# Will this change to a Trainium2 kernel pass its check?

The kernel runs 3 model parts in a row (dino, conformer, roberta) on the 8 cores of one Trainium2 chip. It is written with Tile and Bass and kept as a source tree under src/, which a build step joins into one file. The check builds it, runs it in the instruction-level simulator with the race detector on, and compares the outputs with a reference. The source before the change passes.

## The change

~~~diff
--- a/src/conformer/mlp_2.py
+++ b/src/conformer/mlp_2.py
@@ -6,7 +6,7 @@
 from src.conformer.mlp import Mlp
 from src.conformer.norm import keep_warm, turn_of
 from src.conformer.traffic import hand_over, send_part, share_tokens
-def mlp_2(c, next_x, beside, late):
+def mlp_2(c, next_x, beside):
     nc = c.nc
     with c.areas["mlp"] as c.ph:
         mlp = Mlp(c, "f2", c.f2up, c.f2down, "b_f2up")
@@ -19,7 +19,6 @@
         vectors = spread_output_vectors(c)
         nc.vector.tensor_scalar(mlp.hid[0], mlp.hid[0], 0.5, None, ALU.mult)
         beside("up")
-        sources = late.send("late", "sent")
         mlp.up_slots_alone((1, 2, 3))
         c.f2up.end()
         beside("down")
@@ -33,7 +32,7 @@
         c.f2down.end()
         keep_warm(c, 9)
         final_rows(c, mlp.moments, x_of, *vectors, next_x)
-        c.exchange.sent("sent", [*(t[:] for t in c.edges), *mlp.parts, c.h[0][:], *sources], block=True)
+        c.exchange.sent("sent", [*(t[:] for t in c.edges), *mlp.parts, c.h[0][:]], block=True)
     for name in ("parameters", "keep", "work", "rows", "singles", "doubles"):
         c.areas[name].end()
 def spread_output_vectors(c):
--- a/src/dino/late.py
+++ b/src/dino/late.py
@@ -26,10 +26,13 @@
         for item, bank, _ in self.settled:
             keep_rows(self.k, item, turned_of(bank), on_act)
         self.settled = []
-    def send(self, sem, sent):
+    def end(self):
         assert not self.todo and not self.open and not self.settled, "there are tiles left"
-        return rows_home(self.k, sem, sent)
-    def end(self):
         self.k.areas["hidden"].end()
         self.lease.end()
+def send_rows(k, sem, sent):
+    k.sources = rows_home(k, sem, sent)
+def rows_sent(k, sent):
+    k.exchange.sent(sent, k.sources, block=True)
+    k.areas["rows"].end()
 
--- a/src/dino/plan.py
+++ b/src/dino/plan.py
@@ -13,7 +13,8 @@
     Area("exps", 12),
     Area("exact", 22),
     Area("mlp", 7),
-    Area("hidden", 32, whole=True),
+    Area("hidden", 26, whole=True),
+    Area("rows", 6, whole=True),
     Area("ln2", 6),
     Area("gates", 4, bufs=3),
     Area("down", 1, bufs=3),
@@ -127,5 +128,6 @@
         self.x2h = hidden.tile([P, 2, KH, TL], F32, "x2h")
         self.down_cols = hidden.tile([P, 2, KH], F32, "down_cols")
         runs = enumerate((KN, KH - KN))
-        self.rows = {(s, i): hidden.tile([TG, G, n * P], BF16, f"rows{s}{i}") for i, n in runs for s in range(2)}
+        to = self.areas["rows"]
+        self.rows = {(s, i): to.tile([TG, G, n * P], BF16, f"rows{s}{i}") for i, n in runs for s in range(2)}
 
--- a/src/roberta/stages.py
+++ b/src/roberta/stages.py
@@ -38,8 +38,7 @@
     steps.ffn.up(1, range(15, 16))
     steps("exp dnB0 dnB1 dnB2 dnB3 fuB0 ftA0 feA0 feA1 feA2 feA3 ftA1 ftA2 feA4@a feA5@a feA6@a feA7@a")
     steps("dnB20 dnB21 dnB22 dnB23 fuB2 dnB30 dnB31 dnB32 dnB33")
-def last_ffn(k, steps, beside):
-    beside()
+def last_ffn(k, steps):
     steps("rA aB0 aB1 gB@p nB0 nB1")
     steps("dnA0 dnA1 dnA2 dnA3 fuA0 tB0 eB0 eB1 eB2 eB3 tB1 tB2 eB4 eB5 eB6 eB7")
     steps("dnA10 dnA11 dnA12 dnA13 fuA1")
@@ -59,7 +58,7 @@
         last.add(i, *of_piece)
     last.share()
     last.finish()
-def layers(k, input_home, beside):
+def layers(k, beside_ffn):
     k.banks = BankQueue(k.arena.psum, FIRST_BANKS)
     steps = None
     for layer in range(NL):
@@ -70,11 +69,10 @@
             k.banks.order()
             after_B, after_A = ("w18", "w18x5") if layer == 1 else ("w18", "w14x6")
             steps(ATTENTION.format(after_A=after_A, after_B=after_B))
-        if layer == 0:
-            input_home()
+        beside_ffn(layer)
         if layer < NL - 1:
             ffn(k, steps, layer)
         else:
-            last_ffn(k, steps, beside)
+            last_ffn(k, steps)
     k.exchange.sent(HOME_SENT, [k.x_in[:, 0, :], *(t[:] for t in k.fin.values())], block=True)
 
--- a/src/schedule.py
+++ b/src/schedule.py
@@ -12,7 +12,7 @@
 from src.dino.attention import attend
 from src.dino.down import mlp_down
 from src.dino.gate_up import rest_of_hidden
-from src.dino.late import LateTiles
+from src.dino.late import LateTiles, rows_sent, send_rows
 from src.dino.ln2 import oproj_ln2_gate_up
 from src.dino.plan import Dino
 from src.dino.start import ln1_and_qk
@@ -81,8 +81,8 @@
         recv = [*(t[:] for t in self.roberta.recv), self.roberta.landing[:], self.roberta.home.landed]
         open_late(c, self.dino.home, self.roberta.x_in, recv, AGAIN, OWN)
         convolution(c, late)
-        mlp_2(c, self.roberta.x_in, self.beside_mlp_2, late)
         late.end()
+        mlp_2(c, self.roberta.x_in, self.beside_mlp_2)
         self.backlog.add(self.dino.home)
         self.backlog.add(c.home)
     def beside_mlp_2(self, what):
@@ -92,5 +92,13 @@
         elif what == "down":
             self.stream.upto(self.roberta.w[0, "w_v"], depth=EASY)
     def run_roberta(self):
-        layers(self.roberta, lambda: send_home(self.conformer, self.roberta.x_in), self.backlog.rest)
+        layers(self.roberta, self.beside_ffn)
+    def beside_ffn(self, layer):
+        if layer == 0:
+            send_home(self.conformer, self.roberta.x_in)
+            send_rows(self.dino, "late", "sent")
+        elif layer == 1:
+            rows_sent(self.dino, "sent")
+        else:
+            self.backlog.rest()
 
~~~

## Review

The diff moves rows_home from mlp_2 to RoBERTa's layer 0 and waits on "sent" in layer 1. Taken from the names in the diff: where are rows_home, send_home, the sent calls, the semaphores "late" and "sent", and the areas "hidden" and "rows" set or used?

~~~text
$ grep -rnE 'rows_home|send_home|\.sent\(|def sent|HOME_SENT|"late"|"sent"|"hidden"|"rows"|beside_mlp_2' src
src/dino/down.py:61:    k.exchange.sent("handed", [k.rows[side, 0][:] for side in range(2)], block=True)
src/dino/traffic.py:67:def rows_home(k, sem, sent):
src/dino/plan.py:16:    Area("hidden", 32, whole=True),
src/dino/plan.py:20:    Area("late", 1, bufs=2),
src/dino/plan.py:122:        mlp, hidden = self.areas["mlp"], self.areas["hidden"]
src/dino/late.py:5:from src.dino.traffic import rows_home
src/dino/late.py:8:        self.k, self.todo, self.lease = k, list(LATE), k.areas["late"]
src/dino/late.py:31:        return rows_home(self.k, sem, sent)
src/dino/late.py:33:        self.k.areas["hidden"].end()
src/dino/ln1.py:11:        rows = lease.tile([P, D], BF16, "rows", bufs=2)
src/schedule.py:11:from src.conformer.traffic import open_early, open_late, send_home
src/schedule.py:84:        mlp_2(c, self.roberta.x_in, self.beside_mlp_2, late)
src/schedule.py:88:    def beside_mlp_2(self, what):
src/schedule.py:95:        layers(self.roberta, lambda: send_home(self.conformer, self.roberta.x_in), self.backlog.rest)
src/common/home.py:4:HOME_SENT = "home_sent"
src/common/home.py:11:    def transfer(self, sem, copies, part=lambda landed: landed, engines=ALL, sent=HOME_SENT):
src/common/exchange.py:104:    def sent(self, name, srcs, block=False):
src/roberta/stages.py:2:from src.common.home import HOME_SENT
src/roberta/stages.py:79:    k.exchange.sent(HOME_SENT, [k.x_in[:, 0, :], *(t[:] for t in k.fin.values())], block=True)
src/roberta/traffic.py:2:from src.common.home import HOME_SENT
src/roberta/traffic.py:28:    k.exchange.sent(done, [u])
src/roberta/traffic.py:49:    k.exchange.go(Transfer(f"home1{i}", sends, acquire=[landed], engines=HALVES, sent=HOME_SENT))
src/roberta/steps.py:26:        if token == "rows":
src/conformer/norm.py:25:    rows = c.areas["rows"].tile([P, D], BF16, f"rows_{name}", tag="rows")
src/conformer/traffic.py:2:from src.common.home import HOME_SENT
src/conformer/traffic.py:22:    c.exchange.open(shared, [*both, "sent", HOME_SENT, "out", "late", *own])
src/conformer/traffic.py:26:    c.exchange.go(*(Transfer.across(f"f2_h{j}", j, (c.h[j][:], c.h[0][:]), sent="sent") for j in (1, 2, 3)))
src/conformer/traffic.py:62:    c.exchange.go(Transfer(f"halo{g}", sends, acquire=[recv[:]], engines=HALF, sent="sent"))
src/conformer/traffic.py:65:    c.exchange.go(Transfer.across(f"x{i}", 1, (next_x[:, 1, cols], next_x[:, 0, cols]), sent=HOME_SENT))
src/conformer/traffic.py:66:def send_home(c, next_x):
src/conformer/mlp_1.py:74:        late.multiply(c.acc2("late")[:, 0:512])
src/conformer/mlp_1.py:78:        c.exchange.sent("p_sent", mlp.parts, block=True)
src/conformer/mlp_2.py:22:        sources = late.send("late", "sent")
src/conformer/mlp_2.py:26:        send = lambda j: lambda half, src: send_part(c, "f2", j, half, src, "sent")
src/conformer/mlp_2.py:36:        c.exchange.sent("sent", [*(t[:] for t in c.edges), *mlp.parts, c.h[0][:], *sources], block=True)
src/conformer/mlp_2.py:37:    for name in ("parameters", "keep", "work", "rows", "singles", "doubles"):
src/conformer/plan.py:13:    Area("rows", 4, bufs=2),
src/conformer/attention.py:173:            c.exchange.sent("q_sent", [sends[0][:]], block=True)
src/conformer/attention.py:182:        c.exchange.sent("mix_sent", [c.mixed[:]], block=True)
~~~

The grep showed rows_home at src/dino/traffic.py:67 and one blocking wait on the name "sent", at src/conformer/mlp_2.py:36; the diff adds a second one on that name in layer 1. From the definition at src/common/exchange.py:104: how does a wait compute its count, and what does a semaphore do between its waits?

~~~text
$ cat -n src/common/exchange.py | sed -n '45,122p'
45	        return sum(self.engine_count(a, copy) for a in range(CORES) for copy in self.table[a] if copy[0] == rank)
46	    def leaving(self, rank):
47	        return sum(self.engine_count(rank, copy) for copy in self.table[rank])
48	    @staticmethod
49	    def engine_count(rank, copy):
50	        return bin(REACH[rank, copy[0]] & copy[3]).count("1")
51	class Exchange:
52	    def __init__(self, tc, stack):
53	        self.tc, self.nc = tc, tc.nc
54	        self.stack = stack.enter_context(contextlib.ExitStack())
55	        self.sems, self.leaving = {}, {}
56	    def open(self, shared, sems):
57	        assert not any(map(any, self.leaving.values())), "sends whose sources nobody has waited for"
58	        sems = [names if isinstance(names, tuple) else (names,) for names in sems]
59	        assert len(set(sum(sems, ()))) == len(sum(sems, ()))
60	        self.stack.close()
61	        block = self.tc.collective(
62	            replica_groups=GROUPS, shared_outs=shared, sems=len(sems), alternate_barrier_sems=True
63	        )
64	        self.cc = self.stack.enter_context(block)
65	        self.sems = {name: sem for names, sem in zip(sems, self.cc.sems, strict=True) for name in names}
66	        self.leaving = {}
67	    def arms(self, *engines):
68	        for arm in self.tc.SwitchCoreId(list(engines), n=NODE):
69	            yield arm, arm.logical % CORES
70	    def go(self, *transfers, announce=True):
71	        uneven = [t for t in transfers if announce and len(set(t.counts)) > 1]
72	        for arm, rank in self.arms(ENG.Pool):
73	            for t in transfers:
74	                for copy in t.table[rank]:
75	                    self._send(arm, *copy, t)
76	            for t in uneven:
77	                if t.counts[rank]:
78	                    self.cc.wait_entry_barrier(synchronizes=[])
79	                    self._arrival(t, t.counts[rank])
80	        for t in transfers:
81	            if t.sent:
82	                left = self.leaving.setdefault(t.sent, [0] * CORES)
83	                for rank in range(CORES):
84	                    left[rank] += t.leaving(rank)
85	            if announce and t not in uneven:
86	                self._arrival(t, t.counts[0])
87	    def _send(self, arm, to, dst, src, engines, transfer):
88	        pa = core_of_rank(arm, to)
89	        self.cc.remote_dma(
90	            dst,
91	            src,
92	            remote_sem=self.sems[transfer.sem],
93	            pid=pa.pnc,
94	            routing_id=pa.rid,
95	            dma_engine_mask=engine_mask(arm, to) & engines,
96	            local_sem=self.sems[transfer.sent] if transfer.sent else None,
97	        )
98	    def _arrival(self, transfer, count):
99	        self.cc.wait_inc(self.sems[transfer.sem], count, acquire=transfer.acquire)
100	    def arrived(self, *transfers):
101	        counts = [sum(t.counts[rank] for t in transfers) for rank in range(CORES)]
102	        assert len({t.sem for t in transfers}) == 1 and len(set(counts)) == 1, counts
103	        self._arrival(transfers[0], counts[0])
104	    def sent(self, name, srcs, block=False):
105	        counts = self.leaving.pop(name)
106	        wait = lambda n: self.cc.wait_inc(self.sems[name], n, acquire_for_writing=srcs, block_collective=block)
107	        if len(set(counts)) == 1:
108	            return wait(counts[0])
109	        for _, rank in self.arms(ENG.Pool):
110	            if counts[rank]:
111	                wait(counts[rank])
112	    def all_to_all(self, sem, dst, src, pattern):
113	        inc = self.cc.remote_dma_broadcast_einops(dst, src, remote_sem=self.sems[sem], rearrange=pattern)
114	        self.cc.wait_inc(self.sems[sem], inc, acquire=[dst])
~~~

The same grep showed "sent" and "late" opened at src/conformer/traffic.py:22 and send_home at line 66. Which names are opened there, on which shared set and at what point, and which transfers count on "sent"?

~~~text
$ cat -n src/conformer/traffic.py | sed -n '1,75p'
1	from src.common.exchange import HALF, Transfer
2	from src.common.home import HOME_SENT
3	from src.common.names import CORES, P, tile_of
4	from src.conformer.config import HALO_TILES, HANDED
5	_PARTS = tuple(f"p{j}{half}" for j in (1, 2, 3) for half in range(2))
6	QUERY_STEPS = ((0,), (1,), (2, 3), (4, 5, 6, 7))
7	EARLY = (
8	    *(f"f1_{t}" for t in _PARTS), ("p_sent", "q_sent", "mix_sent"), *(f"q{i}" for i in range(len(QUERY_STEPS))),
9	    "k", "v", *(f"mix{s}" for s in range(1, CORES)),
10	)
11	LATE = (
12	    *(f"f2_h{j}" for j in (1, 2, 3)), *(f"f2_{t}" for t in _PARTS), *(f"halo{g}" for g in range(len(HALO_TILES))),
13	    *(f"x{i}" for i in range(len(HANDED))),
14	)
15	def open_early(c):
16	    recv = [t[:] for t in (c.q_recv, c.k_recv, c.v_recv, c.mix_recv, *c.part.values())]
17	    c.exchange.open(recv, EARLY)
18	def open_late(c, late_home, next_x, next_recv, again, own):
19	    recv = [t[:] for t in (*c.halo_recv, *c.h[1:], *c.part.values())]
20	    both = [*zip(LATE, again), *LATE[len(again) :]]
21	    shared = [*recv, next_x[:, 1, :], *next_recv, c.home.landed, late_home.landed]
22	    c.exchange.open(shared, [*both, "sent", HOME_SENT, "out", "late", *own])
23	def slot(j):
24	    return (j + 1) % CORES
25	def share_tokens(c):
26	    c.exchange.go(*(Transfer.across(f"f2_h{j}", j, (c.h[j][:], c.h[0][:]), sent="sent") for j in (1, 2, 3)))
27	def send_part(c, name, j, half, src, sent):
28	    c.exchange.go(Transfer.across(f"{name}_p{j}{half}", j, (c.part[j][:, half, :], src), sent=sent))
29	GROUP_SLOTS = ((1, 2, 3), (2, 1, 3))
30	def send_group(c, i, half, src):
31	    now = []
32	    for j in sorted({slots[i] for slots in GROUP_SLOTS}):
33	        theirs = lambda rank, j=j: GROUP_SLOTS[rank // 2 % 2][i] == j
34	        sends = lambda rank, j=j, theirs=theirs: [(rank ^ j, c.part[j][:, half, :], src)] if theirs(rank) else []
35	        now.append(Transfer(f"f1_p{j}{half}", sends, sent="p_sent"))
36	        c.groups.setdefault((j, half), []).append(now[-1])
37	    c.exchange.go(*now, announce=False)
38	def groups_arrived(c):
39	    for transfers in c.groups.values():
40	        c.exchange.arrived(*transfers)
41	def all_to_all(c, name, dst, src):
42	    c.exchange.all_to_all(name, dst, src, "R p S n -> S p R n")
43	def send_queries(c, src):
44	    def group(i, steps):
45	        to = lambda rank, j: (rank - slot(j)) % CORES
46	        sends = lambda rank: [(to(rank, j), c.q_recv[:, slot(j), :], src[:, to(rank, j), :]) for j in steps]
47	        return Transfer(f"q{i}", sends, engines=HALF, sent="q_sent")
48	    c.exchange.go(*(group(i, steps) for i, steps in enumerate(QUERY_STEPS)))
49	def send_mix(c, j, src):
50	    s = CORES - j
51	    sends = lambda rank: [((rank + j) % CORES, c.mix_recv[:, s, :], src)]
52	    c.exchange.go(Transfer(f"mix{s}", sends, engines=HALF, sent="mix_sent"))
53	def send_halo(c, g):
54	    recv, src, shape = c.halo_recv[g], c.edges[g], c.edges[g].shape
55	    zeros = c.consts.zeros[:, 0 : shape[2] * shape[3]].rearrange("p (a b) -> p a b", b=shape[3])
56	    def sends(rank):
57	        left, right, tile = src[:, 0, :, :], src[:, 1, :, :], tile_of(rank)
58	        first, last = tile == 0, tile == CORES - 1
59	        to_left = (rank, recv[:, 0, :, :], zeros) if first else (tile_of(tile - 1), recv[:, 1, :, :], left)
60	        to_right = (rank, recv[:, 1, :, :], zeros) if last else (tile_of(tile + 1), recv[:, 0, :, :], right)
61	        return [to_left, to_right]
62	    c.exchange.go(Transfer(f"halo{g}", sends, acquire=[recv[:]], engines=HALF, sent="sent"))
63	def hand_over(c, next_x, i):
64	    cols = slice(*HANDED[i])
65	    c.exchange.go(Transfer.across(f"x{i}", 1, (next_x[:, 1, cols], next_x[:, 0, cols]), sent=HOME_SENT))
66	def send_home(c, next_x):
67	    rows = lambda rank: slice(P * tile_of(rank), P * (tile_of(rank) + 1))
68	    home = lambda landed, rank: [(0, landed[rows(rank), :], next_x[:, 0, :])]
69	    c.exchange.go(c.home.transfer("out", home))
~~~

The same grep showed rows_home defined at src/dino/traffic.py:67. What does it send, from which tiles, with which acquire list, and what does it return as sources?

~~~text
$ cat -n src/dino/traffic.py | sed -n '1,80p'
1	from src.common.exchange import QUARTER, Transfer
2	from src.common.names import CORES, DIE, P, round_of, tile_of
3	from src.dino.config import G, KH, KN, NC, NEXT_D, NEXT_T, TG, TL, output_tile
4	from src.dino.plan import FPC, HANDED, NFC
5	ATTENTION = (*(f"h{c}" for c in range(NC)), "gotA", "gotB")
6	MLP = (
7	    "ln2_0", "ln2_1", *(f"hid{c}" for c in range(NFC)), "x2", "handed",
8	    *(f"next{m0}{side}" for m0, _, side in HANDED),
9	)
10	def open_attention(k):
11	    k.exchange.open([k.h[:], k.gotA[:], k.gotB[:]], ATTENTION)
12	def open_mlp(k, next_in):
13	    k.next_x, k.handed = next_in.rounds, {}
14	    k.exchange.open([k.h2all[:], k.hid_got[:], k.x2h[:], *next_in.buffers], MLP)
15	def to_pair(k, sem, *copies, **how):
16	    k.exchange.go(Transfer.across(sem, 1, *copies, **how))
17	def exchange_heads(k):
18	    pattern = "R p (S t) -> S p R t"
19	    k.exchange.all_to_all("gotA", k.gotA[:], k.mixA[:], pattern)
20	    k.exchange.all_to_all("gotB", k.gotB[0 : P // 2], k.mixB[:], pattern)
21	    for tok in (slice(0, TG), slice(TG, TL)):
22	        last = k.nc.vector.tensor_copy(k.gotB[P // 2 : P, 0::2, tok], k.gotB[0 : P // 2, 1::2, tok])
23	    return last
24	def send_hidden(k, c):
25	    f = slice(c * FPC, (c + 1) * FPC)
26	    to_pair(k, f"hid{c}", *((k.hid_got[:, side, f, :], k.hid[c][:, side, :, :]) for side in range(2)))
27	def output_runs(side):
28	    return (0, KN, KN * side), (KN, KH - KN, 2 * KN + (KH - KN) * side)
29	def send_residual(k):
30	    def run(i):
31	        m, n, _ = output_runs(0)[i]
32	        first = lambda rank: output_runs(1 - rank % 2)[i][2]
33	        to = lambda rank: k.x2h[:, rank % 2, m : m + n]
34	        return to, lambda rank: k.x2[:, first(rank) : first(rank) + n, :]
35	    to_pair(k, "x2", run(0), run(1), acquire=[k.x2h[:]])
36	def first_run(rank, side):
37	    return 8 * side + G * (rank // 2)
38	HALVED = (8, 9)
39	def pieces(first):
40	    out = []
41	    for g in range(G):
42	        start = (first + g) * TG
43	        at, end = start, min(start + TG, NEXT_T)
44	        while at < end:
45	            most = TG // 2 if first + g in HALVED else TG
46	            stop = min(end, (at // P + 1) * P, at + most)
47	            out.append((at // P, at % P, stop - at, g, at - start))
48	            at = stop
49	    return out
50	def hand_over(k, c):
51	    m0, n, side = HANDED[c]
52	    rows = k.rows[side, 0]
53	    def sends(rank):
54	        col, out = output_tile(m0, rank % 2) * P, []
55	        for tile, row, count, g, at in pieces(first_run(rank, side)):
56	            src = rows[at : at + count, g, m0 * P : (m0 + n) * P]
57	            for reader in (tile_of(tile) ^ j for j in range(DIE)):
58	                x = k.next_x[round_of(reader, tile)]
59	                out.append((reader, x[row : row + count, col : col + n * P], src))
60	        return out
61	    cols = [slice(lo + m0 * P, lo + (m0 + n) * P) for lo in range(0, NEXT_D, KN * P)]
62	    there = [x[:, c] for x in k.next_x[2 * side :] for c in cols]
63	    t = k.handed[m0, side] = Transfer(f"next{m0}{side}", sends, there, engines=QUARTER, sent="handed")
64	    k.exchange.go(t, announce=False)
65	def arrived(k, m0, side):
66	    k.exchange.arrived(k.handed[m0, side])
67	def rows_home(k, sem, sent):
68	    def copies(landed, rank):
69	        runs, out = landed.rearrange("(s p) n -> p s n", p=TG), []
70	        for side in range(2):
71	            at = first_run(rank, side)
72	            for i, (m, n, _) in enumerate(output_runs(0)):
73	                col = output_tile(m, rank % 2) * P
74	                out.append((0, runs[:, at : at + G, col : col + n * P], k.rows[side, i][:]))
75	        return out
76	    k.exchange.go(k.home.transfer(sem, copies, sent=sent))
77	    return [t[:] for t in k.rows.values()]
~~~

Hazards from these files and the diff: a second count on "sent" after the wait in mlp_2; backlog work on landed rows before "late" is sent; bytes of area "rows" now alive longer; a Pool block in layer 1. In src/schedule.py of the diff: when are homes queued and drained?

~~~text
$ cat -n src/schedule.py | sed -n '28,97p'
28	            schedule.run_dino()
29	            schedule.run_conformer()
30	            schedule.run_roberta()
31	class Schedule:
32	    def __init__(self, prog, ins, outs):
33	        self.prog, self.ins, self.outs = prog, ins, outs
34	        self.stream, self.backlog = prog.stream, prog.backlog
35	    def run_dino(self):
36	        k = self.dino = Dino(self.prog, self.ins[0], self.outs[0])
37	        k.place_attention()
38	        open_attention(k)
39	        ln1_and_qk(k)
40	        attend(k)
41	        k.place_mlp()
42	        x_in = Input(self.prog)
43	        open_mlp(k, x_in)
44	        oproj_ln2_gate_up(k)
45	        for engine in (self.prog.nc.scalar, self.prog.nc.tensor):
46	            self.prog.read_sides(engine)
47	        rest_of_hidden(k)
48	        self.conformer = Conformer(self.prog, self.ins[1], self.outs[1], x_in)
49	        self.conformer.place()
50	        self.conformer.make_constants()
51	        self.stream.upto(self.conformer.f1up, behind=k.hidden_done, depth=BRISK)
52	        self.stream.upto(self.conformer.last_vector, depth=EASY)
53	        mlp_down(k, self.beside_down, self.ahead_of_last_rows)
54	        self.late = LateTiles(k)
55	    def beside_down(self, i):
56	        c = self.conformer
57	        if i == 4:
58	            self.prog.preload(ACTF.Sqrt)
59	        elif i == 5:
60	            c.inputs = InputMoments(c)
61	            arrived(self.dino, 0, 0)
62	            c.inputs.count(0, 0, 1)
63	        elif i == 6:
64	            arrived(self.dino, 2, 0)
65	            c.inputs.root(0)
66	        elif i == 7:
67	            self.first = round_turn(c, 0, c.inputs.end(0))
68	    def ahead_of_last_rows(self):
69	        c = self.conformer
70	        c.turn_block(0)
71	        for k in (0, 4):
72	            self.first.turn(range(k, k + 4))
73	    def run_conformer(self):
74	        c, late = self.conformer, self.late
75	        for m0 in (0, 2):
76	            arrived(self.dino, m0, 1)
77	        open_early(c)
78	        mlp_1(c, self.first, late)
79	        attention(c, late)
80	        self.roberta = Roberta(self.prog, self.ins[2], self.outs[2])
81	        recv = [*(t[:] for t in self.roberta.recv), self.roberta.landing[:], self.roberta.home.landed]
82	        open_late(c, self.dino.home, self.roberta.x_in, recv, AGAIN, OWN)
83	        convolution(c, late)
84	        mlp_2(c, self.roberta.x_in, self.beside_mlp_2, late)
85	        late.end()
86	        self.backlog.add(self.dino.home)
87	        self.backlog.add(c.home)
88	    def beside_mlp_2(self, what):
89	        if what == "up":
90	            self.stream.upto(self.roberta.w[0, "w_q"], depth=EASY)
91	            prepare(self.roberta)
92	        elif what == "down":
93	            self.stream.upto(self.roberta.w[0, "w_v"], depth=EASY)
94	    def run_roberta(self):
95	        layers(self.roberta, lambda: send_home(self.conformer, self.roberta.x_in), self.backlog.rest)
~~~

The printed transfer code goes through home.transfer and the current exchange, whose open asserts at line 57. From the names in src/schedule.py's hunk and exchange.py: what does home transfer do, what does the backlog do with a home, and where is an exchange opened or closed?

~~~text
$ grep -rnE 'backlog|Backlog|exchange\.open|open_late|open_mlp|landed|\.drain|\.rest\(|def (rest|add|upto)|\.home\b|beside_ffn|beside\(' src
src/dino/down.py:57:                beside(i)
src/dino/sidejobs.py:46:                    nc.vector.drain()
src/dino/sidejobs.py:48:                    nc.vector.drain()
src/dino/traffic.py:11:    k.exchange.open([k.h[:], k.gotA[:], k.gotB[:]], ATTENTION)
src/dino/traffic.py:12:def open_mlp(k, next_in):
src/dino/traffic.py:14:    k.exchange.open([k.h2all[:], k.hid_got[:], k.x2h[:], *next_in.buffers], MLP)
src/dino/traffic.py:68:    def copies(landed, rank):
src/dino/traffic.py:69:        runs, out = landed.rearrange("(s p) n -> p s n", p=TG), []
src/dino/traffic.py:76:    k.exchange.go(k.home.transfer(sem, copies, sent=sent))
src/dino/ln2.py:19:    def add(self, slots):
src/dino/attention.py:43:            nc.vector.drain()
src/dino/attention.py:46:        def add(mix, exact):
src/dino/attention.py:55:            nc.vector.drain()
src/dino/attention.py:62:            nc.vector.drain()
src/dino/gate_up.py:54:def rest_of_hidden(k):
src/schedule.py:11:from src.conformer.traffic import open_early, open_late, send_home
src/schedule.py:19:from src.dino.traffic import arrived, open_attention, open_mlp
src/schedule.py:34:        self.stream, self.backlog = prog.stream, prog.backlog
src/schedule.py:43:        open_mlp(k, x_in)
src/schedule.py:81:        recv = [*(t[:] for t in self.roberta.recv), self.roberta.landing[:], self.roberta.home.landed]
src/schedule.py:82:        open_late(c, self.dino.home, self.roberta.x_in, recv, AGAIN, OWN)
src/schedule.py:86:        self.backlog.add(self.dino.home)
src/schedule.py:87:        self.backlog.add(c.home)
src/schedule.py:95:        layers(self.roberta, lambda: send_home(self.conformer, self.roberta.x_in), self.backlog.rest)
src/common/home.py:9:        self.landed = exchange.nc.dram_tensor(f"{layer}_landed", list(out.shape), BF16)[:, :]
src/common/home.py:11:    def transfer(self, sem, copies, part=lambda landed: landed, engines=ALL, sent=HOME_SENT):
src/common/home.py:12:        sends = lambda rank: copies(self.landed, rank)
src/common/home.py:13:        return Transfer(sem, sends, acquire=[part(self.landed)], engines=engines, sent=sent)
src/common/home.py:16:            for dst, src in copies(self.landed, rank):
src/common/home.py:24:        return engine.dma_start(out=view(self.out), in_=view(self.landed) if src is None else src)
src/common/home.py:25:class Backlog:
src/common/home.py:28:    def add(self, home, rows=128):
src/common/home.py:31:    def rest(self):
src/common/stream.py:61:    def upto(self, weight, behind=None, depth=RING):
src/common/order.py:12:    def add(self, inst):
src/common/matmul.py:6:def add_rows(nc, out, ident, rows, first=False, last=False):
src/common/matmul.py:28:    def rest(self, ks, js):
src/common/matmul.py:43:def add_bias(nc, out, in_, bias, on_act):
src/common/program.py:4:from src.common.home import Backlog, Home
src/common/program.py:14:        self.backlog = Backlog(self.exchange)
(66 lines in all)
~~~

exchange.py:99 and 106 showed that the waits for arrivals and for sent sources go through wait_inc, with acquire_for_writing and block_collective for "sent". Where in lib/ is wait_inc defined, and with it block_collective, to see which engine waits and how the count is taken?

~~~text
$ grep -rnE 'def wait_inc|block_collective|acquire_for_writing' lib/concourse
(library or docs, not printed)
~~~

The diff splits "hidden" of 32 into 26 and "rows" of 6, both with whole=True. Which file defines Area and places areas?

~~~text
$ grep -rnE 'class Area|whole|Area\(|areas|class Arena|arena\b.*=|def (end|place|lease)' src
src/dino/down.py:30:    with k.areas["down"] as lease, k.areas["rows_ps"] as turned_ps:
src/dino/down.py:31:        ps = k.areas["down_ps"]
src/dino/down.py:63:    k.areas["mlp"].end()
src/dino/down.py:64:    k.areas["keep"].end()
src/dino/sidejobs.py:37:        self.run(lambda: k.vec.turn(bank, k.consts.ident), lambda: k.vec.store(k.areas["keep"]))
src/dino/units.py:70:            whole = -(-n // UB)
src/dino/units.py:71:    return low, high, whole
src/dino/start.py:15:        k.areas["ln1"] as lease,
src/dino/start.py:16:        k.areas["turned_ps"] as turn_ps,
src/dino/start.py:17:        k.areas["qk_ps"] as qk_ps,
src/dino/start.py:24:    k.areas["x_in"].end()
src/dino/start.py:120:        k.areas["x_in"].end(*(tag for tag in k.areas["x_in"].rings if tag.startswith("xt")))
src/dino/ln2.py:77:    lease = k.areas["ln2"]
src/dino/ln2.py:79:    bank = lambda i: k.areas["mlp_ps"].tile([P, 512], F32, f"b{i}")
src/dino/guard.py:9:    nc, keep = k.nc, k.areas["keep"]
src/dino/plan.py:9:    Area("keep", 13, whole=True),
src/dino/plan.py:10:    Area("x_in", 23),
src/dino/plan.py:11:    Area("ln1", 14),
src/dino/plan.py:12:    Area("attention", 74),
src/dino/plan.py:13:    Area("exps", 12),
src/dino/plan.py:14:    Area("exact", 22),
src/dino/plan.py:15:    Area("mlp", 7),
src/dino/plan.py:16:    Area("hidden", 32, whole=True),
src/dino/plan.py:17:    Area("ln2", 6),
src/dino/plan.py:18:    Area("gates", 4, bufs=3),
src/dino/plan.py:19:    Area("down", 1, bufs=3),
src/dino/plan.py:20:    Area("late", 1, bufs=2),
src/dino/plan.py:21:    Area("turned_ps", banks=2),
src/dino/plan.py:22:    Area("qk_ps", banks=6, bufs=2),
src/dino/plan.py:23:    Area("attention_ps", banks=8),
src/dino/plan.py:24:    Area("mlp_ps", banks=8),
src/dino/plan.py:25:    Area("down_ps", banks=5, bufs=5),
src/dino/plan.py:26:    Area("rows_ps", banks=2, bufs=2),
src/dino/plan.py:41:        x_in, ins, keep = self.areas["x_in"], self.ins, self.areas["keep"]
src/dino/plan.py:99:    def place_attention(self):
src/dino/plan.py:100:        keep, att = self.areas["keep"], self.areas["attention"]
src/dino/plan.py:121:    def place_mlp(self):
src/dino/plan.py:122:        mlp, hidden = self.areas["mlp"], self.areas["hidden"]
src/dino/attention.py:84:    whole = n_pair + head2_blocks()[2]
src/dino/attention.py:122:            if u == whole:
(169 lines in all)
~~~

The lines showed that both homes join the backlog at src/schedule.py:86-87, which with the change comes before "late" is sent, while the reads wait for a drain not yet shown; arena lines were cut off. From Area in the plan hunk and the layer branches in the schedule hunk: which file defines areas, and what are NL, OWN and AGAIN?

~~~text
$ grep -rnE '\bNL\b.*=|class (Area|Arena|Areas|Lease)|whole[:=] ?(bool|False)|^(OWN|AGAIN|KN|KH|KN, KH|G|TG|TL|NFC|FPC)\b.*=|exchange\.open\(|backlog\.|done\b.*sent|"sent"' src
src/dino/traffic.py:11:    k.exchange.open([k.h[:], k.gotA[:], k.gotB[:]], ATTENTION)
src/dino/traffic.py:14:    k.exchange.open([k.h2all[:], k.hid_got[:], k.x2h[:], *next_in.buffers], MLP)
src/dino/config.py:11:TL = T // CORES
src/dino/config.py:12:G = 2
src/dino/config.py:13:TG = TL // G
src/dino/config.py:16:KH = KT // 2
src/dino/config.py:23:KN = NEXT_D // P // 2
src/dino/plan.py:29:NFC = FH // FC
src/dino/plan.py:30:FPC = FC // P
src/schedule.py:86:        self.backlog.add(self.dino.home)
src/schedule.py:87:        self.backlog.add(c.home)
src/schedule.py:95:        layers(self.roberta, lambda: send_home(self.conformer, self.roberta.x_in), self.backlog.rest)
src/common/arena.py:48:class Arena:
src/common/arena.py:55:class Area:
src/common/arena.py:56:    def __init__(self, name, kib=0, banks=0, whole=False, bufs=1):
src/common/arena.py:62:class Lease:
src/roberta/traffic.py:7:AGAIN, OWN = [*ARRIVALS, *DONES], ["home0", *(f"home1{i}" for i in range(PIECES))]
src/roberta/config.py:3:NL = 3
src/roberta/plan.py:66:        raw.load(PLACES[1][1], 0, ins["b_o"][1:NL, :], add=True)
src/conformer/traffic.py:17:    c.exchange.open(recv, EARLY)
src/conformer/traffic.py:22:    c.exchange.open(shared, [*both, "sent", HOME_SENT, "out", "late", *own])
src/conformer/traffic.py:26:    c.exchange.go(*(Transfer.across(f"f2_h{j}", j, (c.h[j][:], c.h[0][:]), sent="sent") for j in (1, 2, 3)))
src/conformer/traffic.py:62:    c.exchange.go(Transfer(f"halo{g}", sends, acquire=[recv[:]], engines=HALF, sent="sent"))
src/conformer/mlp_2.py:22:        sources = late.send("late", "sent")
src/conformer/mlp_2.py:26:        send = lambda j: lambda half, src: send_part(c, "f2", j, half, src, "sent")
src/conformer/mlp_2.py:36:        c.exchange.sent("sent", [*(t[:] for t in c.edges), *mlp.parts, c.h[0][:], *sources], block=True)
~~~

NL is 3 (src/roberta/config.py:3), so the branches run for layers 0, 1 and 2; Area is in src/common/arena.py:55; DONES lie in AGAIN, separate from "sent". How does arena.py place areas that stay alive, and can a later area be placed on bytes of "rows" before its end?

~~~text
$ cat -n src/common/arena.py | sed -n '1,80p'
1	from concourse.tile import free_sbuf_bytes_per_partition
2	from src.common.names import BANK, BANKS, F32, bytes_of
3	GRAIN = 32
4	class Space:
5	    def __init__(self, size):
6	        self.free = [(0, size)]
7	    def take(self, n, high=False):
8	        gaps = reversed(self.free) if high else self.free
9	        gap = next((g for g in gaps if g[1] - g[0] >= n), None)
10	        if gap is None:
11	            return None
12	        first, end = gap
13	        at = end - n if high else first
14	        i = self.free.index(gap)
15	        self.free[i : i + 1] = [g for g in ((first, at), (at + n, end)) if g[0] < g[1]]
16	        return at
17	    def give(self, at, n):
18	        self.free = sorted([*self.free, (at, at + n)])
19	        joined = []
20	        for first, end in self.free:
21	            if joined and joined[-1][1] == first:
22	                joined[-1] = (joined[-1][0], end)
23	            else:
24	                joined.append((first, end))
25	        self.free = joined
26	class Memory:
27	    def __init__(self, pool, size, grain):
28	        self.pool, self.grain, self.space = pool, grain, Space(size)
29	        self.taken = {}
30	        self.tags = 0
31	    def grains(self, n):
32	        return -(-n // self.grain) * self.grain
33	    def take(self, n, who, high=False):
34	        n = self.grains(n)
35	        at = self.space.take(n, high)
36	        if at is None:
37	            raise MemoryError(f"{who} wants {n} bytes; free: {self.space.free}; taken:\n{self.map()}")
38	        self.taken[at] = n, who
39	        return at
40	    def give(self, at):
41	        n, _ = self.taken.pop(at)
42	        self.space.give(at, n)
43	    def map(self):
44	        return "\n".join(f"  {at:6d} {n:6d} {who}" for at, (n, who) in sorted(self.taken.items()))
45	    def place(self, at, shape, dtype, name, bufs=1, tag=None):
46	        self.tags += 1
47	        return self.pool.tile(shape, dtype, name=name, tag=tag or f"{name}.{self.tags}", bufs=bufs, offset=at)
48	class Arena:
49	    def __init__(self, tc, stack):
50	        size = free_sbuf_bytes_per_partition(tc) // GRAIN * GRAIN
51	        self.sbuf = Memory(stack.enter_context(tc.sbuf_pool(name="sbuf", bufs=1)), size, GRAIN)
52	        self.psum = Memory(stack.enter_context(tc.psum_pool(name="psum", bufs=1)), BANK * BANKS, BANK)
53	    def areas(self, layer, *areas):
54	        return {a.name: Lease(self.psum if a.banks else self.sbuf, layer, a) for a in areas}
55	class Area:
56	    def __init__(self, name, kib=0, banks=0, whole=False, bufs=1):
57	        self.name, self.banks, self.whole, self.bufs = name, banks, whole, bufs
58	        self.size = BANK * banks or 1024 * kib
59	class Ring:
60	    def __init__(self, at, size, bufs, tag):
61	        self.at, self.size, self.bufs, self.tag = at, size, bufs, tag
62	class Lease:
63	    def __init__(self, memory, layer, area):
64	        self.memory, self.area, self.name = memory, area, f"{layer} {area.name}"
65	        self.rings, self.used, self.at = {}, 0, None
66	    def tile(self, shape, dtype, name, tag=None, bufs=None):
67	        tag, bufs = tag or name, bufs or self.area.bufs
68	        if tag not in self.rings:
69	            size = self.memory.grains(bytes_of(shape, dtype))
70	            self.memory.tags += 1
71	            self.rings[tag] = Ring(self._take(size * bufs, tag), size, bufs, f"{self.name}.{tag}.{self.memory.tags}")
72	        ring = self.rings[tag]
73	        assert bytes_of(shape, dtype) <= ring.size, f"{name}: larger than the first tile of {ring.tag}"
74	        return self.memory.place(ring.at, shape, dtype, name, ring.bufs, ring.tag)
75	    def _take(self, n, tag):
76	        self.used += n
77	        if self.used > self.area.size:
78	            raise MemoryError(f"{self.name}: {self.used} bytes with {tag}, its plan says {self.area.size}")
79	        if not self.area.whole:
80	            return self.memory.take(n, f"{self.name}.{tag}")
~~~

The earlier grep put Backlog at src/common/home.py:25 with add at 28 and rest at 31. Does add issue a read of landed at once, ahead of the "late" transfer, and on which condition does rest read it?

~~~text
$ cat -n src/common/home.py | sed -n '1,45p'
1	from src.common.exchange import ALL, Transfer
2	from src.common.names import BF16, ENG
3	from src.common.order import Apart
4	HOME_SENT = "home_sent"
5	class Home:
6	    def __init__(self, exchange, layer, out):
7	        self.exchange, self.nc = exchange, exchange.nc
8	        self.out = out[:, :]
9	        self.landed = exchange.nc.dram_tensor(f"{layer}_landed", list(out.shape), BF16)[:, :]
10	        self.apart = Apart(exchange.tc, "no two stores write the same part of the output")
11	    def transfer(self, sem, copies, part=lambda landed: landed, engines=ALL, sent=HOME_SENT):
12	        sends = lambda rank: copies(self.landed, rank)
13	        return Transfer(sem, sends, acquire=[part(self.landed)], engines=engines, sent=sent)
14	    def read(self, copies):
15	        for _, rank in self.exchange.arms(ENG.SP):
16	            for dst, src in copies(self.landed, rank):
17	                self.nc.sync.dma_start(out=dst, in_=src)
18	    def store(self, view, src=None, on_act=False):
19	        for _, rank in self.exchange.arms(*((ENG.Activation, ENG.SP) if on_act else (ENG.SP,))):
20	            if rank == 0:
21	                self.apart.add(self.copy_out(view, src, on_act))
22	    def copy_out(self, view, src=None, on_act=False):
23	        engine = self.nc.scalar if on_act else self.nc.sync
24	        return engine.dma_start(out=view(self.out), in_=view(self.landed) if src is None else src)
25	class Backlog:
26	    def __init__(self, exchange):
27	        self.exchange, self.todo = exchange, []
28	    def add(self, home, rows=128):
29	        for lo in range(0, home.out.shape[0], rows):
30	            self.todo.append((home, lambda t, lo=lo: t[lo : lo + rows, :]))
31	    def rest(self):
32	        self.run(len(self.todo))
33	    def run(self, n=1):
34	        now, self.todo = self.todo[:n], self.todo[n:]
35	        for _, rank in self.exchange.arms(ENG.SP):
36	            if rank == 0:
37	                for home, view in now:
38	                    home.copy_out(view)
~~~

Backlog.add only lists work (home.py:28-30), and a copy-out starts in run, reached by rest in layer 2. Space.take takes the first gap that fits, or with high=True the last (arena.py:7-13), and Lease refuses excess over the plan (arena.py:75-78). From the plan hunk: do the tiles of "hidden" fit in 26 KiB and the four row tiles in 6 KiB?

~~~text
$ grep -rnE 'hidden\.tile|^[A-Z][A-Z_0-9, ]* = .*' src/dino
src/dino/down.py:6:AHEAD = 5
src/dino/down.py:7:SOON = 3
src/dino/traffic.py:5:ATTENTION = (*(f"h{c}" for c in range(NC)), "gotA", "gotB")
src/dino/traffic.py:6:MLP = (
src/dino/traffic.py:38:HALVED = (8, 9)
src/dino/config.py:2:T = 1152
src/dino/config.py:3:NT = T // P
src/dino/config.py:4:D = 1536
src/dino/config.py:5:KT = D // P
src/dino/config.py:6:H = 3
src/dino/config.py:7:E = 64
src/dino/config.py:8:HD = H * E
src/dino/config.py:9:F = 4096
src/dino/config.py:10:TH = T // 2
src/dino/config.py:11:TL = T // CORES
src/dino/config.py:12:G = 2
src/dino/config.py:13:TG = TL // G
src/dino/config.py:14:FH = F // 2
src/dino/config.py:15:FT = FH // P
src/dino/config.py:16:KH = KT // 2
src/dino/config.py:17:EPS = 1e-6
src/dino/config.py:18:CHUNKS = ((0, P), (P, P), (2 * P, P), (3 * P, P), (4 * P, E))
src/dino/config.py:19:NC = len(CHUNKS)
src/dino/config.py:20:COL_Q01, COL_QK2, COL_K01, COL_V = 0, P, 2 * P, 3 * P
src/dino/config.py:21:BIAS_Q01, BIAS_K01, BIAS_QK2, BIAS_V01, BIAS_V2 = range(5)
src/dino/config.py:22:NEXT_T, NEXT_D = 1024, 1024
src/dino/config.py:23:KN = NEXT_D // P // 2
src/dino/units.py:4:NB = NT * NT
src/dino/units.py:5:UB = 4
src/dino/units.py:6:RING = 6
src/dino/units.py:7:SCALE = 0.125
src/dino/units.py:8:HEAD2_BANKS = (0, 2)
src/dino/units.py:9:HEAD2_QUERIES = (range(0, 5), range(5, NT))
src/dino/start.py:9:WARM = 24
src/dino/start.py:10:WARM_BEHIND_TURN, WARM_BEHIND_FIRST = 4, 6
src/dino/start.py:11:Q_EARLY, Q_ON_ACT = 5, 3
src/dino/start.py:12:V_FIRST = 3
src/dino/ln2.py:8:SLOTS = CORES + CORES // 2
src/dino/ln2.py:38:PIECES = (slice(0, 7), slice(7, KT))
src/dino/ln2.py:39:LN2_STEPS = (1, 3, 5)
(62 lines in all)
~~~

The last lines gave KT = 1536/128 = 12, so KH = 6, and KN = 1024/128/2 = 4. Per partition each side needs 2 x (4+2) x 128 x 2 = 3072 bytes, both sides 6144, exactly 6 KiB; the hidden tile lines were cut off, but the old plan of 32 KiB held these rows too, so 26 KiB remain enough.

## Verdict

1. The change sends DINO's rows in RoBERTa layer 0, waits for them in layer 1, ends "hidden" before mlp_2, and gives the rows their own area.
2. Count on "sent": mlp_2.py:36 used to wait for everything. Now Exchange.sent pops the mlp_2 count (exchange.py:105), and rows_home starts a new one (exchange.py:82). Both waits use block=True and the sends are on Pool. That the wait holds later sends is likely; the body of wait_inc was not read, so this stays open in part. No exchange opens after open_late, so the assert at exchange.py:57 cannot fire.
3. Sources: sent names the rows in acquire_for_writing before their area ends, so later tenants of those bytes wait.
4. Early read of landed: Backlog.add only lists work (home.py:28-30). The copy-out comes through rest in layer 2 (NL = 3), after the "late" arrival with its acquire (home.py:13).
5. Plan sizes: 2 x 2 x 6 x 128 x 2 = 6144 bytes fill "rows" exactly, and "hidden" loses the same 6144.
6. The risk that weighs most is the arena: 6 KiB stay taken through layer 0, where first fit (arena.py:7-12) could fail or a weight load could wait on the layer 1 release. Later placements were not read, so this is open. The wait depends on the rows' own sends alone, so a cycle is unlikely; 26 KiB become free sooner. The outcome is likely a pass.

Forecast: passes.

## The check

~~~text
tile_stack_dino_conformer_roberta.py: 48 modules, 3821 lines
Relative error of output 0 in the simulator: 2.994e-03
Relative error of output 1 in the simulator: 4.750e-03
Relative error of output 2 in the simulator: 6.783e-03
1 passed
~~~

## What the pass rests on

The check passed, which agrees with the answer. Left open before was how a wait on "sent" holds later sends and writers. An earlier grep pointed to lib/concourse/tile.py:727-806: what does wait_inc do with acquire_for_writing and with block_collective?

~~~text
$ cat -n lib/concourse/tile.py | sed -n '727,806p'
(library or docs, not printed)
~~~

The same earlier grep pointed to lib/concourse/open_sends.py:656, where a message speaks of an executed wait. Which situation with sources that are still being sent does that code reject?

~~~text
$ cat -n lib/concourse/open_sends.py | sed -n '600,675p'
(library or docs, not printed)
~~~

tile.py:745-749 showed that on a collective's own slot the wait executes on Pool with block_collective=True, and the later sends of this collective are then held until the count is there; without that flag the marker is no executed wait on Pool. The message at open_sends.py:652-659 refuses a reset of the descriptor rings that may still be read by a send with its own local_sem, if GpSimd has not waited for its count on all paths. What orders a later send that counts on the same slot behind a marker without block_collective?

~~~text
$ grep -rnE 'data_deps_only|same (slot|semaphore).*(send|batch)|SemaphoreRace' lib/concourse
(library or docs, not printed)
~~~

The diff's hunks in mlp_2.py show the wait on "sent" for edges, parts and h ahead of the area ends, and the new sends on "sent" come afterwards in layer 0. Which lines of src/conformer/mlp_2.py now hold that wait and what follows it?

~~~text
$ cat -n src/conformer/mlp_2.py | sed -n '8,50p'
8	from src.conformer.traffic import hand_over, send_part, share_tokens
9	def mlp_2(c, next_x, beside):
10	    nc = c.nc
11	    with c.areas["mlp"] as c.ph:
12	        mlp = Mlp(c, "f2", c.f2up, c.f2down, "b_f2up")
13	        own = mlp.up_begin(0)
14	        turn_of(c, "f", c.m, "g_f2", "b_f2", lambda k: c.h[0][:, k, :]).ahead(of_tile(c.x), SHARED_TURN, own.by_k)
15	        nc.vector.scalar_tensor_tensor(c.pre[:], c.bias_sum[:], 0.5, c.x[:], op0=ALU.mult, op1=ALU.add)
16	        share_tokens(c)
17	        c.prog.preload(ACTF.Silu)
18	        c.stream.upto(c.f2down, behind=mlp.silu(0, own), depth=STEADY)
19	        vectors = spread_output_vectors(c)
20	        nc.vector.tensor_scalar(mlp.hid[0], mlp.hid[0], 0.5, None, ALU.mult)
21	        beside("up")
22	        mlp.up_slots_alone((1, 2, 3))
23	        c.f2up.end()
24	        beside("down")
25	        send = lambda j: lambda half, src: send_part(c, "f2", j, half, src, "sent")
26	        mlp.down_others([(mlp.hid[j], mlp.kept[j], send(j)) for j in (2, 3, 1)])
27	        part = c.part[2][:].rearrange("p a b -> p (a b)")
28	        nc.vector.scalar_tensor_tensor(c.pre[:], part, 0.5, c.pre[:], op0=ALU.mult, op1=ALU.add)
29	        mlp.split_pre()
30	        c.prog.preload(ACTF.Sqrt)
31	        x_of = mlp.down_own(3, 1)
32	        c.f2down.end()
33	        keep_warm(c, 9)
34	        final_rows(c, mlp.moments, x_of, *vectors, next_x)
35	        c.exchange.sent("sent", [*(t[:] for t in c.edges), *mlp.parts, c.h[0][:]], block=True)
36	    for name in ("parameters", "keep", "work", "rows", "singles", "doubles"):
37	        c.areas[name].end()
38	def spread_output_vectors(c):
39	    out = []
40	    for name, on_act in (("g_out", True), ("b_out", False)):
41	        rows = c.ph.tile([P, D], BF16, f"{name}_rows")
42	        for lo in (0, 512):
43	            bank = c.acc(f"{name}{lo}")[:]
44	            c.along.spread(name, bank, lo, last=True)
45	            copy(c.nc, rows[:, lo : lo + 512], bank, on_act)
46	        out.append(rows)
47	    return out
48	def final_rows(c, m, x_of, gain, bias, next_x):
49	    m.aggregate()
50	    m.root()
~~~

In the changed kernel mlp_2.py:35 holds the blocking wait for the first count on "sent", ahead of the sends of late.py's send_rows on the same slot. Can the increments of both sets meet one wait when block=True is taken from line 35?

The wait at mlp_2.py:35 ends the first set of sends on "sent" (tokens, halos, parts). With block=True Pool executes it, so the new second set from rows_home, on the same slot in layer 0, is not issued before the first count is complete. Without it the marker executes nothing on Pool; a later writer of edges, parts or h waits for the first count alone, and finished row sends could add to that count while a part is still being read. Nothing that was read orders those increments behind that wait, so the race detector should report a SemaphoreRace.

~~~diff
--- a/src/conformer/mlp_2.py
+++ b/src/conformer/mlp_2.py
@@ -32,7 +32,7 @@
         c.f2down.end()
         keep_warm(c, 9)
         final_rows(c, mlp.moments, x_of, *vectors, next_x)
-        c.exchange.sent("sent", [*(t[:] for t in c.edges), *mlp.parts, c.h[0][:]], block=True)
+        c.exchange.sent("sent", [*(t[:] for t in c.edges), *mlp.parts, c.h[0][:]])
     for name in ("parameters", "keep", "work", "rows", "singles", "doubles"):
         c.areas[name].end()
 def spread_output_vectors(c):
~~~

Semaphore race: the build likely goes through, and the simulator should stop with SemaphoreRace on the "sent" slot, where increments by the row sends are not ordered with a wait for the first count.

~~~text
tile_stack_dino_conformer_roberta.py: 48 modules, 3821 lines
Relative error of output 0 in the simulator: 2.994e-03
Relative error of output 1 in the simulator: 4.750e-03
Relative error of output 2 in the simulator: 6.783e-03
1 passed
~~~

The patched kernel passed, so this run reported no race between the two sets at mlp_2.py:35; what kept them apart, if anything did, is not shown. The other guard is that copy-out by rest follows the "late" arrival in program order. In lib/, which check reports a read of landed DRAM bytes that nothing has written?

~~~text
$ grep -rnE '[Uu]ninitialized|potentially conflicting' lib/concourse
(library or docs, not printed)
~~~

bass_interp_rust.pyi:1131 and 1165 showed that the simulator has a check for reads of unwritten DRAM. The change leaves the copy-out of DINO's landed rows behind the send by the layer order in src/schedule.py. What does the check report when the backlog is drained in layer 0 ahead of send_rows, and nothing else changes?

In the changed kernel the "late" transfer, which fills DINO's landed rows, is traced in layer 0, though the backlog lists them before that. Backlog.rest runs in layer 2, so the SP copy-out is a later read of landed and waits through the acquire at home.py:13. Draining ahead of send_rows takes this program order away: on rank 0 the copy-out has no arrival to wait for and reads DRAM rows before the peers wrote them. The check for unwritten reads should stop the run; a data race with the remote writes is the less likely report.

~~~diff
--- a/src/schedule.py
+++ b/src/schedule.py
@@ -96,6 +96,7 @@
     def beside_ffn(self, layer):
         if layer == 0:
             send_home(self.conformer, self.roberta.x_in)
+            self.backlog.rest()
             send_rows(self.dino, "late", "sent")
         elif layer == 1:
             rows_sent(self.dino, "sent")
~~~

Bad read: the build likely goes through and the simulator should stop in the worker of core 0 with an uninitialized read of DINO's landed DRAM tensor by a copy-out DMA of the backlog.

~~~text
tile_stack_dino_conformer_roberta.py: 48 modules, 3822 lines
E   concourse.bass_interp.WorkerFailure: Worker process crashed during simulation: 1 (exit code 1)
E   Worker 1 raised bass_rust.NonfiniteError: dino_landed has 98304 nan elements, 50%
E   caused by RuntimeError: in instruction I-22037: OpDebugInfo(OpDebugInfoData { op_name: None, tensorizer_id: None, filename: Some("tile_stack_dino_conformer_roberta.py"), lineno: Some(647), bass_funcname: Some("common_home__Home.copy_out"), kernel_name: Some("test_tile_stack_dino_conformer_roberta:timed_kernel"), 
1 failed
~~~

## Why

The changed kernel passed. In src/schedule.py, beside_ffn calls send_rows in layer 0 and backlog.rest in layer 2, so the copy-out of dino_landed is traced after the "late" transfer, whose acquire names landed (src/common/home.py:13). With rest placed ahead of send_rows, worker 1 failed in copy_out: dino_landed had 98304 nan elements, 50%. The runs do not isolate the layer 1 wait on "sent" or the "rows" area of 6 KiB.

The first try slipped in expecting a SemaphoreRace without block=True at src/conformer/mlp_2.py:35: that kernel passed, and the pass does not show what, if anything, kept the two sets of sends on "sent" apart.

In these runs, the copy-out of dino_landed held when traced after the send that fills it, and failed when traced before it.

Read before the verdict: src/common/exchange.py:45-122, src/conformer/traffic.py:1-75, src/dino/traffic.py:1-80, src/schedule.py:28-97, src/common/arena.py:1-80, src/common/home.py:1-45.
